# Will this change to a Trainium2 kernel pass its check?

The kernel runs 3 model parts in a row (vith, stable3, phimoe) on the 8 cores of one Trainium2 chip. It is written with Tile and Bass and kept as a source tree under src/, which a build step joins into one file. The check builds it, runs it in the instruction-level simulator with the race detector on, and compares the outputs with a reference. The source before the change passes.

## The change

~~~diff
--- a/src/common/sections.py
+++ b/src/common/sections.py
@@ -4,10 +4,7 @@
         "qkT P w_o w_up w_down own b_o b_down xo got mix mT h2 h2T x1 all2 hid0 hid1 part0 part1 part2 inbox y0 n1 nT row3 "
         "bcol rows4 angles raw3 w3 tmp3 alln hn w_o3 gates gates_f chosen chosen_b count route pick pick_g back gates_all "
         "chosen_all w_gate0 w_gate1 w_gate1b w_upm cs sn P3a0 P3a1 P3b0 P3b1 part3 y1 qkT3 qk3 v3 mix3 inbox3 mT3 rot turn "
-        "w_dn_b w_dn_a h hall y1b hid_rows sg hid4 hxT yx backs0 backs1 res inbox4 "
-    ).split(),
-    "phimoe_down": (
-        "backs0 backs1 inbox4 res y2 eye w_upm "
+        "w_dn_b w_dn_a h hall y1b hid_rows sg hid4 hxT yx backs0 backs1 res inbox4 y2 "
     ).split(),
 }
 def finished(k, name, a, d):
--- a/src/phimoe/finish.py
+++ b/src/phimoe/finish.py
@@ -14,6 +14,7 @@
     if i == 0:
         pe.wait_ge(s.r_b, 2 * GAIN)
         pe.wait_ge(s.r_m, GAIN)
+        dve.wait_ge(s.r_res, GAIN)
     pe.wait_ge(s.d_free, max(d - 1, 0))
     for r in range(8):
         op = pe.matmul(out, (T.backs0, T.backs1)[i][:, r, :], T.inbox4[:, r, :], start=r == 0, stop=r == 7)
--- a/src/phimoe/further.py
+++ b/src/phimoe/further.py
@@ -1,4 +1,3 @@
-import concourse.bass as bass
 from concourse.kernels.custom_comms import collective
 from src.common.softmax import multiply
 from src.common.types import ALL, BF, FN, OP
@@ -28,20 +27,24 @@
             multiply(k, experts.back_pieces(k, slot, i, c))
             sums = T.part4[:, i, c * 1024 : c * 1024 + 1024].rearrange("p (u n) -> p u n", u=2)
             k.dve.tensor_tensor(sums, slot[:], sums, OP.add)
-def add(k):
+def add(k, y2, out):
     nc, T = k.nc, k.t
     part, total = (nc.dram_tensor(n, [256, 2048], BF) for n in ("further_part", "further_total"))
     nc.sync.dma_start(out=part.rearrange("(i p) n -> p i n", i=2), in_=T.part4[:])
     collective(k.tc, "AllReduce", OP.add, ALL, ins=[part[:, :]], outs=[total[:, :]])
-    nc.sync.dma_start(out=T.extra[:], in_=total.rearrange("(i p) n -> p i n", i=2)[:, :, bass.ds(k.pid * 256, 256)])
-    k.dve.tensor_tensor(T.res[:], T.res[:], T.extra[:], OP.add)
-def passes(k, count, n=1):
+    for i in range(2):
+        rows = slice(128 * i, 128 * i + 128)
+        nc.sync.dma_start(out=T.part4[:, i], in_=total[rows, :])
+        nc.sync.dma_start(out=T.extra[:], in_=y2[i][:, :])
+        k.dve.tensor_tensor(T.extra[:], T.extra[:], T.part4[:, i], OP.add)
+        nc.sync.dma_start(out=out[rows, :], in_=T.extra[:], cond=k.pid == 0)
+def passes(k, count, y2, out, n=1):
     with k.tc.If(count > n * SLOTS, preferred_fallthrough_block=False):
         if n == 1:
             k.dve.memset(k.t.part4[:], 0.0)
         one(k)
         if n < PASSES - 1:
-            passes(k, count, n + 1)
+            passes(k, count, y2, out, n + 1)
         if n == 1:
-            add(k)
+            add(k, y2, out)
 
--- a/src/phimoe/order.py
+++ b/src/phimoe/order.py
@@ -4,21 +4,21 @@
 def first_pass(k, a, d, y1b):
     experts.clear(k)
     a, d = experts.gather(k, a, d)
-    a = held = experts.gates(k, a, d)
-    for h in range(2):
-        a = stable3_finish.fold_rows(k, 1, h, a)
-    stable3_finish.send_second(k, y1b, a)
-    d = experts.hidden(k, d, held)
+    a = experts.gates(k, a, d)
+    d = experts.hidden(k, d, a)
     warm.keep_d(k, d, some(k), 3)
     a = experts.units(k, a, d)
     warm.keep_d(k, d, some(k), 3)
     a, d = experts.down(k, a, d)
     finish.send_experts(k, a, d)
+    for h in range(2):
+        a = stable3_finish.fold_rows(k, 1, h, a)
+    stable3_finish.send_second(k, y1b, a)
     return a, d
 def some(k):
     return k.t.w_upm[:, 0].rearrange("p b n -> p (b n)")[:, :512]
 def output(k, a, d, y2):
-    warm.keep_d(k, d, some(k), 12)
+    warm.keep_d(k, d, some(k), 14)
     for i in range(2):
         d = finish.combine(k, i, d)
         finish.send_output(k, i, d, y2)
--- a/src/phimoe/plan.py
+++ b/src/phimoe/plan.py
@@ -33,8 +33,8 @@
     "y2": (199552, (128, 2, 256), BF, 8, 9),
     "part4": (143360, (128, 2, 2048), BF, 8, 9),
     "yx2": (151552, (128, 2048), BF, 8, 9),
-    "extra": (155648, (128, 2, 256), BF, 8, 9),
-    "back2": (156672, (128, 256), BF, 8, 9),
+    "extra": (155648, (128, 2048), BF, 8, 9),
+    "back2": (159744, (128, 256), BF, 8, 9),
 }
 EARLY = ["g_p", "b_p", "gates", "gates_all"]
 FIRST = [f"gate0{i}" for i in range(PIECES)] + [f"gate1{i}" for i in range(PIECES - 2)]
--- a/src/schedule.py
+++ b/src/schedule.py
@@ -1,4 +1,4 @@
-from src.common.exchange import GAIN, PAIR_GAIN, SENT
+from src.common.exchange import PAIR_GAIN, SENT
 from src.common.sections import finished
 from src.common.types import BF
 from src.phimoe import further
@@ -8,7 +8,7 @@
 def settle(k):
     s, pool = k.s, k.pool
     vith_sends = (s.t_mix, 1), (s.t_h2, 3), (s.t_n, 2), (s.t_p0, 2), (s.t_p1, 2), (s.t_p2, 2)
-    other_sends = (s.t_q0, 4), (s.t_q1, 4), (s.t_h, 1), (s.t_m, 1), (s.t_y, 7), (s.t_cr, 3), (s.hello, 1)
+    other_sends = (s.t_q0, 4), (s.t_q1, 4), (s.t_h, 1), (s.t_m, 1), (s.t_y, 9), (s.t_cr, 3), (s.hello, 1)
     for sem, n in vith_sends + other_sends:
         pool.wait_ge(sem, SENT * n)
 def store(k, out, src):
@@ -16,37 +16,34 @@
 def store_rows(k, out, rows):
     store(k, out.rearrange("(a b) n -> b a n", b=16), rows[:, :].rearrange("(a b) n -> b a n", b=16))
 def run(k):
-    tc, nc, s, outs, counted = k.tc, k.nc, k.s, k.outs, k.t.count
+    tc, nc, s, outs = k.tc, k.nc, k.s, k.outs
     y0 = nc.dram_tensor("y0_all", [768, 1280], BF, addr_space="Shared")
+    y1 = [nc.dram_tensor(f"y1_{g}", [256, 2560], BF, addr_space="Shared") for g in range(2)]
     y2 = [nc.dram_tensor(f"y2_{i}", [128, 2048], BF, addr_space="Shared") for i in range(2)]
-    y1, y1b = (nc.dram_tensor(n, [256, 2560], BF, addr_space="Shared") for n in ("y1_first", "y1_second"))
-    done = {(s.r_y00, PAIR_GAIN): [y0[:, :]], (s.r_y01, PAIR_GAIN): [y0[:, :]], (s.r_res, GAIN): [k.t.res[:]]}
-    done |= {(s.r_y10, PAIR_GAIN): [y1[:, :]], (s.r_y11, PAIR_GAIN): [y1b[:, :]]}
-    done |= {(s.t_m, SENT): [y1[:, :], y1b[:, :]]}
+    done = {(s.r_y00, PAIR_GAIN): [y0[:, :]], (s.r_y01, PAIR_GAIN): [y0[:, :]]}
+    done |= {(s.r_y10, PAIR_GAIN): [y1[0][:, :]], (s.r_y11, PAIR_GAIN): [y1[1][:, :]]}
+    done |= {(s.t_m, SENT): [y[:, :] for y in y1]}
+    done |= {(s.r_y20, PAIR_GAIN): [y2[0][:, :]], (s.r_y21, PAIR_GAIN): [y2[1][:, :]]}
     with tc.tile_critical(name="main", done=done):
         a, d = vith.front(k)
         a, d = vith.attention(k, a, d)
         a, d = vith.owner(k, a, d)
         a, d = vith.mlp_groups(k, a, d)
         a, d = stable3.first(k, a, d, y0)
-        a, d = stable3.second(k, a, d, y1)
+        a, d = stable3.second(k, a, d, y1[0])
         k.sp.wait_ge(s.t_q1, 4 * SENT)
-        a, d = phimoe.first_pass(k, a, d, y1b)
+        a, d = phimoe.first_pass(k, a, d, y1[1])
+        a, d = phimoe.output(k, a, d, y2)
         settle(k)
         done |= finished(k, "main", a, d)
     store_rows(k, outs[0], y0)
-    store_rows(k, outs[1][:256, :], y1)
-    (count,) = nc.values_load_multi_w_load_instructions(
-        counted[0:1, 0:1], min_val=0, max_val=256, skip_runtime_bounds_check_because="a count of 256 tokens", bass_reorder=False
-    )[1]
-    further.passes(k, count)
-    store_rows(k, outs[1][256:, :], y1b)
-    done = {(s.r_y20, PAIR_GAIN): [y2[0][:, :]], (s.r_y21, PAIR_GAIN): [y2[1][:, :]]}
-    with tc.tile_critical(name="phimoe_down", done=done):
-        a, d = phimoe.output(k, 0, 0, y2)
-        k.pool.wait_ge(s.t_y, 9 * SENT)
-        done |= finished(k, "phimoe_down", a, d)
+    for g in range(2):
+        store_rows(k, outs[1][256 * g : 256 * g + 256, :], y1[g])
     for i in range(2):
         store_rows(k, outs[2][128 * i : 128 * i + 128, :], y2[i])
+    (count,) = nc.values_load_multi_w_load_instructions(
+        k.t.count[0:1, 0:1], min_val=0, max_val=256, skip_runtime_bounds_check_because="a count of 256 tokens", bass_reorder=False
+    )[1]
+    further.passes(k, count, y2, outs[2])
     k.close.close()
 
~~~

## Review

The diff resizes extra to (128, 2048) at 155648 and moves back2 to 159744 in src/phimoe/plan.py. Which tiles, offsets and lifetimes does that plan list around those bytes?

~~~text
$ cat -n src/phimoe/plan.py | sed -n '1,75p'
1	from concourse import mybir
2	from src.common.types import BF, F32
3	from src.phimoe.config import PIECES
4	TENSORS = {
5	    "gates": (8352, (128, 2, 2), BF, 0, 8),
6	    "gates_all": (8896, (128, 2, 16), BF, 0, 8),
7	    "chosen_all": (8960, (128, 2, 16), BF, 4, 8),
8	    "gates_f": (11808, (128, 4), F32, 4, 8),
9	    "chosen": (11840, (128, 4), F32, 4, 8),
10	    "chosen_b": (11872, (128, 4), BF, 4, 8),
11	    "count": (11904, (128, 1), mybir.dt.int32, 4, 8),
12	    "route": (11936, (128, 72), F32, 4, 8),
13	    "pick": (12224, (128, 2, 128), BF, 4, 8),
14	    "pick_g": (12736, (128, 2, 128), BF, 4, 8),
15	    "back": (13248, (128, 256), BF, 4, 8),
16	    "w_gate0": (75776, (128, 16, 448), BF, 3, 8),
17	    "w_gate1": (90112, (128, 12, 448), BF, 3, 8),
18	    "w_gate1b": (100864, (128, 4, 448), BF, 4, 8),
19	    "w_upm": (104448, (128, 2, 16, 448), BF, 4, 8),
20	    "w_dn_b": (62720, (128, 3, 2048), BF, 7, 8),
21	    "w_dn_a": (31744, (128, 4, 2048), BF, 8, 8),
22	    "h": (58624, (64, 2048), BF, 7, 7),
23	    "hall": (190336, (128, 2, 2048), BF, 7, 8),
24	    "hid_rows": (4768, (128, 512), BF, 8, 8),
25	    "sg": (48128, (128, 448), F32, 8, 8),
26	    "hid4": (29696, (128, 4, 128), BF, 8, 8),
27	    "hxT": (25600, (128, 16, 128), BF, 8, 8),
28	    "yx": (165376, (128, 2048), BF, 9, 9),
29	    "backs0": (50944, (128, 8, 128), BF, 6, 9),
30	    "backs1": (162816, (128, 8, 128), BF, 6, 9),
31	    "inbox4": (200576, (128, 8, 256), BF, 8, 9),
32	    "res": (198528, (128, 2, 256), BF, 7, 9),
33	    "y2": (199552, (128, 2, 256), BF, 8, 9),
34	    "part4": (143360, (128, 2, 2048), BF, 8, 9),
35	    "yx2": (151552, (128, 2048), BF, 8, 9),
36	    "extra": (155648, (128, 2, 256), BF, 8, 9),
37	    "back2": (156672, (128, 256), BF, 8, 9),
38	}
39	EARLY = ["g_p", "b_p", "gates", "gates_all"]
40	FIRST = [f"gate0{i}" for i in range(PIECES)] + [f"gate1{i}" for i in range(PIECES - 2)]
41	MIDDLE = [f"gate1{i}" for i in range(PIECES - 2, PIECES)] + [f"up{x}{i}" for i in range(2) for x in range(2)]
42	MIDDLE_B = [f"up{x}{i}" for i in range(2, PIECES) for x in range(2)]
43	LATE_B = [f"dn1{j}" for j in range(3)]
44	LATE_A = [f"dn0{j}{h}" for j in range(3) for h in range(2)] + ["dn03", "dn13"]
~~~

Lines 34 to 37 of src/phimoe/plan.py put part4 at 143360, yx2 at 151552 and extra at 155648; the enlarged extra ends at 155648 + 4096 = 159744, where back2 now starts, and backs1 starts at 162816. The diff also moves stable3_finish.fold_rows behind finish.send_experts. Which tiles does it read, and on which semaphores does it wait?

~~~text
$ cat -n src/stable3/finish.py | sed -n '1,60p'
1	from src.common.exchange import GAIN, credit, push
2	from src.common.fold import chunk, sums
3	def fold_rows(k, g, h, a):
4	    s, T, pe, act, rows, slot = k.s, k.t, k.pe, k.act, slice(32 + 32 * g, 64 + 32 * g), k.pa[a % 2]
5	    pe.wait_ge((s.r_in2, s.r_in3)[h], 2 * GAIN * (g + 1))
6	    pe.wait_ge(s.a_free, max(a - 1, 0))
7	    sums(k, slot, T.inbox3, 1280 * h, 320, last=False)
8	    for c in range(4):
9	        op = pe.matmul(slot[chunk(c), 0, :320], T.eye[:96, rows], T.y0[:, 320 * c : 320 * c + 320], start=False, stop=True)
10	    op.then_inc(s.a_full, 1)
11	    act.wait_ge(s.a_full, a + 1)
12	    for c in range(4):
13	        lo = 1280 * h + 320 * c
14	        op = act.copy((T.y1, T.y1b)[g][rows, lo : lo + 320], slot[chunk(c), 0, :320])
15	    op.then_inc(s.a_free, 1)
16	    return a + 1
17	def give_credit(k, after_a):
18	    k.pool.wait_ge(k.s.a_free, after_a)
19	    credit(k, k.s.cr2)
20	def send_first(k, y1, after_a):
21	    k.pool.wait_ge(k.s.a_free, after_a)
22	    dst = y1[:, :].rearrange("(i r p) n -> i r p n", i=2, r=8)
23	    push(k, dst, k.t.y1[32:64, :], k.s.r_y10, k.s.t_y, repeat="R (i p) n -> S i R p n", sizes={"i": 2})
24	def send_second(k, y1, after_a):
25	    k.pool.wait_ge(k.s.a_free, after_a)
26	    dst = y1[:, :].rearrange("(i r p) n -> i r p n", i=2, r=8)
27	    push(k, dst, k.t.y1b[64:96, :], k.s.r_y11, k.s.t_y, repeat="R (i p) n -> S i R p n", sizes={"i": 2})
~~~

The look at src/phimoe/plan.py gave the offsets inside that plan but no tile of other stages. Since fold_rows now runs after the experts, which stable3 tiles lie in bytes that phimoe tiles use?

~~~text
$ cat -n src/stable3/plan.py | sed -n '1,60p'
1	from src.common.types import BF, F32
2	TENSORS = {
3	    "row3": (9856, (128, 2, 480), BF, 2, 7),
4	    "bcol": (11776, (128, 20, 32), BF, 0, 2),
5	    "cs": (15616, (128, 4, 20), BF, 0, 7),
6	    "sn": (15776, (128, 4, 20), BF, 0, 7),
7	    "angles": (15936, (128, 2, 4, 10), BF, 0, 7),
8	    "raw3": (101376, (128, 3, 2, 10, 320), BF, 0, 3),
9	    "w3": (31744, (128, 10, 3, 320), BF, 2, 7),
10	    "tmp3": (195456, (128, 2, 960), F32, 2, 3),
11	    "alln": (190336, (128, 2, 8, 10, 32), BF, 4, 6),
12	    "hn": (200576, (128, 10, 512), BF, 4, 7),
13	    "w_o3": (16384, (128, 3, 2560), BF, 5, 7),
14	    "P3a0": (53504, (128, 2, 384), BF, 5, 7),
15	    "P3a1": (55040, (128, 2, 384), BF, 5, 7),
16	    "P3b0": (56576, (128, 2, 512), BF, 5, 7),
17	    "P3b1": (186496, (128, 2, 512), BF, 6, 7),
18	    "qkT3": (133120, (128, 8, 512), BF, 5, 7),
19	    "qk3": (141312, (128, 4, 8, 128), BF, 5, 7),
20	    "v3": (149504, (128, 4, 4, 81), BF, 5, 7),
21	    "part3": (152576, (128, 2, 2560), BF, 6, 7),
22	    "y1": (178816, (96, 2560), BF, 7, 9),
23	    "y1b": (20480, (96, 2560), BF, 8, 8),
24	    "mix3": (4768, (128, 4, 384), BF, 4, 7),
25	    "inbox3": (165376, (128, 2, 2560), BF, 5, 8),
26	    "mT3": (175616, (128, 2, 3, 128), BF, 5, 7),
27	    "rot": (210816, (128, 2, 8, 20), F32, 5, 7),
28	    "turn": (2848, (128, 2, 8, 20), F32, 5, 7),
29	}
30	SMALL = ["g_s", "b_s", "cos", "sin"]
31	EARLY = ["q0", "q1", "k0", "k1", "v0", "v1"]
32	LATE = ["w_o30", "w_o31", "w_o32"]
~~~

Lines 7 and 9 of src/stable3/finish.py read T.inbox3, T.eye and T.y0; line 25 of src/stable3/plan.py puts inbox3 at 165376, 2 x 2560 x 2 = 10240 bytes long, and line 28 of src/phimoe/plan.py puts yx at 165376 too. Hazard one: yx may be written before the moved fold. Hazard two: y1b or y0 may share bytes with expert tiles. Hazard three: a_full counts or credits may block. Which engine writes yx, and where?

~~~text
$ cat -n src/phimoe/experts.py | sed -n '56,130p'
56	        yield slot[:, u, :], T.back2[:, i * 128 : i * 128 + 128], T.yx2[:, lo : lo + 512], True, True
57	def landed(k, last):
58	    for n in range(N[last] - 3, N[last] + 1):
59	        k.pe.wait_ge(k.s.ld[n % 16], 16 * (n // 16 + 1))
60	def ring(k, q, a, d):
61	    s = k.s
62	    return ((k.act, s.a_free, s.a_full, a, k.pa[a % 2]), (k.dve, s.d_free, s.d_full, d, k.pd[d % 2]))[q % 2]
63	def gather(k, a, d):
64	    s = k.s
65	    k.pe.wait_ge(s.r_h, GAIN)
66	    for q in range(4):
67	        eng, free, full, n, slot = ring(k, q, a, d)
68	        k.pe.wait_ge(free, max(n - 1, 0))
69	        multiply(k, gather_pieces(k, slot, q)).then_inc(full, 1)
70	        eng.wait_ge(full, n + 1)
71	        gathered(k, eng, slot, q).then_inc(free, 1)
72	        a, d = a + (q % 2 == 0), d + q % 2
73	    return a, d
74	def clear(k):
75	    k.dve.memset(k.t.hid_rows[:, UNITS:], 0.0)
76	    k.dve.memset(k.t.hid4[:64, 3, 64:], 0.0)
77	def gates(k, a, d):
78	    s, T, pe, act, slot = k.s, k.t, k.pe, k.act, k.pa[a % 2]
79	    landed(k, "up17")
80	    for q, (free, n) in enumerate(((s.a_free, a - 1), (s.d_free, d - 1), (s.a_free, a), (s.d_free, d))):
81	        pe.wait_ge(free, n)
82	        op = multiply(k, unit_pieces(k, slot, "gate", range(4 * q, 4 * q + 4)))
83	    op.then_inc(s.a_full, 1)
84	    act.wait_ge(s.a_full, a + 1)
85	    act.activation(T.sg[:], slot[:, 0, :UNITS], FN.Silu).then_inc(s.a_free, 1)
86	    return a + 1
87	def hidden(k, d, after_a):
88	    s, T, pe, dve = k.s, k.t, k.pe, k.dve
89	    pe.wait_ge(s.d_free, max(d - 1, 0))
90	    multiply(k, unit_pieces(k, k.pd[d % 2], "up")).then_inc(s.d_full, 1)
91	    dve.wait_ge(s.a_free, after_a)
92	    dve.wait_ge(s.d_full, d + 1)
93	    dve.tensor_tensor(T.hid_rows[:, :UNITS], T.sg[:], k.pd[d % 2][:, 0, :UNITS], OP.mult).then_inc(s.d_free, 1)
94	    return d + 1
95	def units(k, a, after_d):
96	    s = k.s
97	    k.pe.wait_ge(s.d_free, after_d)
98	    k.pe.wait_ge(s.a_free, max(a - 1, 0))
99	    flip_units(k, k.pa[a % 2]).then_inc(s.a_full, 1)
100	    k.act.wait_ge(s.a_full, a + 1)
101	    flipped_units(k, k.act.copy, k.pa[a % 2]).then_inc(s.a_free, 1)
102	    return a + 1
103	def down(k, a, d):
104	    landed(k, "dn13")
105	    k.pe.wait_ge(k.s.a_free, a)
106	    for c in range(4):
107	        eng, free, full, n, slot = ring(k, c, a, d)
108	        k.pe.wait_ge(free, max(n - 1, 0))
109	        multiply(k, down_pieces(k, slot, c)).then_inc(full, 1)
110	        eng.wait_ge(full, n + 1)
111	        (eng.copy if c % 2 == 0 else eng.tensor_copy)(k.t.yx[:, c * 512 : c * 512 + 512], slot[:, 0, :]).then_inc(free, 1)
112	        a, d = a + (c % 2 == 0), d + c % 2
113	    return a, d
~~~

Lines 108 to 111 of src/phimoe/experts.py show yx written by the engines of ring, act for even c and dve for odd c, over 4 x 512 columns, which is 4096 bytes at 165376, the first bytes of inbox3. This comes before the moved fold. Who writes inbox3, and which lines in src/ increment or wait on r_in2 and r_in3?

~~~text
$ grep -rnE 'inbox3|r_in2|r_in3|\byx\b|stable3_finish\.|give_credit|cr2' src
src/stable3/order.py:99:            finish.give_credit(k, a)
src/stable3/plan.py:25:    "inbox3": (165376, (128, 2, 2560), BF, 5, 8),
src/stable3/finish.py:5:    pe.wait_ge((s.r_in2, s.r_in3)[h], 2 * GAIN * (g + 1))
src/stable3/finish.py:7:    sums(k, slot, T.inbox3, 1280 * h, 320, last=False)
src/stable3/finish.py:17:def give_credit(k, after_a):
src/stable3/finish.py:19:    credit(k, k.s.cr2)
src/stable3/out_proj.py:42:        k.pool.wait_ge(s.cr2, GAIN)
src/stable3/out_proj.py:45:    scatter_tile(k, T.inbox3[:, i % 2, cols], T.part3[:, i % 2, cols], (s.r_in2, s.r_in3)[h], (s.t_q0, s.t_q1)[i % 2])
src/common/sections.py:6:        "chosen_all w_gate0 w_gate1 w_gate1b w_upm cs sn P3a0 P3a1 P3b0 P3b1 part3 y1 qkT3 qk3 v3 mix3 inbox3 mT3 rot turn "
src/common/sections.py:7:        "w_dn_b w_dn_a h hall y1b hid_rows sg hid4 hxT yx backs0 backs1 res inbox4 "
src/common/sems.py:14:    "r_in0", "r_in1", "r_in2", "r_in3", "r_m",
src/common/sems.py:19:    "cr0", "cr2", "hello",
src/vith/order.py:120:    finish.give_credit(k, g, d)
src/vith/finish.py:14:def give_credit(k, g, after_d):
src/phimoe/experts.py:111:        (eng.copy if c % 2 == 0 else eng.tensor_copy)(k.t.yx[:, c * 512 : c * 512 + 512], slot[:, 0, :]).then_inc(free, 1)
src/phimoe/order.py:9:        a = stable3_finish.fold_rows(k, 1, h, a)
src/phimoe/order.py:10:    stable3_finish.send_second(k, y1b, a)
src/phimoe/plan.py:28:    "yx": (165376, (128, 2048), BF, 9, 9),
src/phimoe/finish.py:10:    push(k, k.t.inbox4[:], k.t.yx[:], k.s.r_m, k.s.t_m, rearrange="R p (S n) -> S p R n", sizes={"S": 8})
~~~

The lines of src/phimoe/experts.py did not show how a tile of two plans at one address is guarded. Where does src/ place the plan's tiles, and which functions or names handle the last two numbers of each entry?

~~~text
$ grep -rnE 'TENSORS|alloc|release|def |race' src/common
src/common/flip.py:2:def blocks(slot, n, width):
src/common/flip.py:4:def flip(k, out, src, rows, js, n):
src/common/norm.py:2:def part(k, n, x, rows, width, quarters):
src/common/norm.py:7:def root(k, n, rows, last):
src/common/norm.py:18:def center(k, n, x, rows, out):
src/common/warm.py:1:def start(k, count):
src/common/warm.py:6:def keep_d(k, d, data, count):
src/common/warm.py:10:def table(k, fn):
src/common/arena.py:2:from src.common.consts import TENSORS as CONSTS
src/common/arena.py:3:from src.phimoe.plan import TENSORS as PHIMOE
src/common/arena.py:4:from src.stable3.plan import TENSORS as STABLE3
src/common/arena.py:5:from src.vith.plan import TENSORS as VITH
src/common/arena.py:8:def size(shape, dtype):
src/common/arena.py:13:def check_plan():
src/common/arena.py:19:def place(k):
src/common/arena.py:25:        setattr(k.t, name, nc.alloc_sbuf_tensor_at(name, list(shape), dtype, offset=BASE + offset))
src/common/arena.py:26:    k.pa, k.pd = ([nc.alloc_psum_tensor(f"{r}{i}", [128, 2, 512], mybir.dt.float32) for i in range(2)] for r in ("pa", "pd"))
src/common/sections.py:13:def finished(k, name, a, d):
src/common/stream.py:7:def load(k, name, dst, src, window=16, **how):
src/common/consts.py:3:TENSORS = {
src/common/consts.py:20:def make(k):
src/common/consts.py:37:def make_sel(k):
src/common/consts.py:47:def col(k, name, j, rows=slice(0, 128)):
src/common/fold.py:2:def chunk(c):
src/common/fold.py:4:def sums(k, slot, inbox, lo, width, last=True):
src/common/fold.py:10:def fold(k, d, inbox, lo, width, recv, arrivals, add, out):
src/common/exchange.py:5:def hello(k):
src/common/exchange.py:7:def push(k, dst, src, recv, sent, **pattern):
src/common/exchange.py:9:def scatter_tile(k, inbox, part, recv, sent):
src/common/exchange.py:11:def credit(k, sem):
src/common/softmax.py:2:def multiply(k, pieces):
src/common/softmax.py:6:def neg_max(k, d, pieces, scores, out, axis):
src/common/softmax.py:13:def lift(k, d, after, blocks, sources, moved, out):
src/common/softmax.py:22:def exp_scores(k, a, pieces, moves):
src/common/softmax.py:31:def weigh(k, d, n, sums, count, out):
src/common/kernel.py:5:def open_kernel(tc, ins, outs):
src/common/kernel.py:9:    k.s = SimpleNamespace(**{n: tc.alloc_semaphore(n) for n in NAMES})
src/common/kernel.py:10:    k.s.ld = [tc.alloc_semaphore(f"ld{i}") for i in range(16)]
~~~

Line 45 of src/stable3/out_proj.py sends into T.inbox3 and line 5 of src/stable3/finish.py is the listed wait on r_in2 and r_in3; line 25 of src/common/arena.py places tiles at BASE plus offset. Does check_plan refuse overlaps, and does it see the moved fold?

~~~text
$ cat -n src/common/arena.py | sed -n '1,30p'
1	from concourse import mybir
2	from src.common.consts import TENSORS as CONSTS
3	from src.phimoe.plan import TENSORS as PHIMOE
4	from src.stable3.plan import TENSORS as STABLE3
5	from src.vith.plan import TENSORS as VITH
6	BASE, END = 16640, 229344
7	TABLE = {**CONSTS, **VITH, **STABLE3, **PHIMOE}
8	def size(shape, dtype):
9	    n = mybir.dt.size(dtype)
10	    for d in shape[1:]:
11	        n *= d
12	    return n
13	def check_plan():
14	    rows = [(o, o + size(sh, dt), a, b, n) for n, (o, sh, dt, a, b) in TABLE.items()]
15	    for i, (lo, hi, a, b, n) in enumerate(rows):
16	        assert lo % 32 == 0 and BASE + hi <= END, (n, lo, hi)
17	        for lo2, hi2, a2, b2, m in rows[:i]:
18	            assert hi <= lo2 or hi2 <= lo or b < a2 or b2 < a, f"{n} {lo}-{hi} phases {a}-{b} and {m} {lo2}-{hi2} phases {a2}-{b2}"
19	def place(k):
20	    check_plan()
21	    nc = k.nc
22	    k.close.enter_context(nc.sbuf_tensor("arena", [128, END - BASE], mybir.dt.uint8))
23	    k.t = type("Tensors", (), {})()
24	    for name, (offset, shape, dtype, _, _) in TABLE.items():
25	        setattr(k.t, name, nc.alloc_sbuf_tensor_at(name, list(shape), dtype, offset=BASE + offset))
26	    k.pa, k.pd = ([nc.alloc_psum_tensor(f"{r}{i}", [128, 2, 512], mybir.dt.float32) for i in range(2)] for r in ("pa", "pd"))
~~~

The look at src/common/sections.py and its neighbours listed sums in src/common/fold.py line 4. Which bytes of inbox3 does sums read for h = 0 and h = 1?

~~~text
$ cat -n src/common/fold.py | sed -n '1,30p'
1	from src.common.types import OP
2	def chunk(c):
3	    return slice(32 * c, 32 * c + 32)
4	def sums(k, slot, inbox, lo, width, last=True):
5	    for i in range(2):
6	        for c in range(4):
7	            cols = slice(lo + c * width, lo + c * width + width)
8	            op = k.pe.matmul(slot[chunk(c), 0, :width], k.t.sel[:, i, :], inbox[:, i, cols], start=i == 0, stop=i == 1 and last)
9	    return op
10	def fold(k, d, inbox, lo, width, recv, arrivals, add, out):
11	    s, pe, dve, slot = k.s, k.pe, k.dve, k.pd[d % 2]
12	    pe.wait_ge(recv, arrivals)
13	    pe.wait_ge(s.d_free, max(d - 1, 0))
14	    sums(k, slot, inbox, lo, width).then_inc(s.d_full, 1)
15	    dve.wait_ge(s.d_full, d + 1)
16	    for c in range(4):
17	        op = dve.tensor_tensor(out(c), slot[chunk(c), 0, :width], add(c), OP.add)
18	    op.then_inc(s.d_free, 1)
19	    return d + 1
~~~

Line 45 of src/stable3/out_proj.py sends T.part3 into T.inbox3 with r_in2 or r_in3. Which waits precede these sends?

~~~text
$ cat -n src/stable3/out_proj.py | sed -n '15,50p'
15	def project(k, i, c, n, after_a):
16	    s, T, pe = k.s, k.t, k.pe
17	    eng, free, full, ps = ((k.act, s.a_free, s.a_full, k.pa), (k.dve, s.d_free, s.d_full, k.pd))[c % 2]
18	    ps, sent = ps[n % 2], (s.t_q0, s.t_q1)[i % 2]
19	    if c == 0:
20	        pe.wait_ge(s.a_free, after_a)
21	        pe.wait_ge(s.cst, 5)
22	        for w in ("w_o30", "w_o31", "w_o32"):
23	            pe.wait_ge(s.ld[N[w] % 16], 16 * (N[w] // 16 + 1))
24	    pe.wait_ge(free, max(n - 1, 0))
25	    for u in range(2):
26	        lo = c * 640 + u * 320
27	        for j in range(3):
28	            op = pe.matmul(ps[:, u, :320], T.mT3[:, i % 2, j, :], T.w_o3[:, j, lo : lo + 320], start=j == 0, stop=j == 2)
29	    op.then_inc(full, 1)
30	    eng.wait_ge(full, n + 1)
31	    if i >= 2:
32	        eng.wait_ge(sent, 2 * SENT)
33	    out = T.part3[:, i % 2, c * 640 : c * 640 + 640].rearrange("p (u n) -> p u n", u=2)
34	    (eng.copy if eng is k.act else eng.tensor_copy)(out, ps[:, :, :320]).then_inc(free, 1)
35	    return n + 1
36	def send(k, i, h, after_a, after_d):
37	    s, T = k.s, k.t
38	    cols = slice(h * 1280, h * 1280 + 1280)
39	    if i == 1 and h == 1:
40	        k.pool.wait_ge(s.hn, 4)
41	    if i == 2 and h == 0:
42	        k.pool.wait_ge(s.cr2, GAIN)
43	    k.pool.wait_ge(s.a_free, after_a)
44	    k.pool.wait_ge(s.d_free, after_d)
45	    scatter_tile(k, T.inbox3[:, i % 2, cols], T.part3[:, i % 2, cols], (s.r_in2, s.r_in3)[h], (s.t_q0, s.t_q1)[i % 2])
~~~

The sends of src/stable3/out_proj.py are called from the stable3 order, where line 99 of src/stable3/order.py also gives the credit. Where does the second pass end, and does anything there wait for the arrivals of the second round in inbox3?

~~~text
$ cat -n src/stable3/order.py | sed -n '60,130p'
60	    a, d = chunk(k, t, 1, a, d, flipped)
61	    a = weighed = weights(k, u, a, lifted)
62	    a, d = chunk(k, t, 2, a, d, flipped)
63	    d = mixed = attend.values(k, u, d, weighed)
64	    a, d = chunk(k, t, 3, a, d, flipped)
65	    a = flipped = out_proj.flip_mix(k, u, a, mixed)
66	    for c in range(4):
67	        a, d = chunk(k, u, c, a, d, flipped)
68	        if t == 0 and c == 1:
69	            qkv.order_tokens(k, 1)
70	    return a, d
71	def first(k, a, d, y0):
72	    held = a
73	    def fold(a, d):
74	        d = vith_order.fold(k, 1, d)
75	        vith_finish.norm_group(k, 8, 1, d)
76	        return a, d
77	    def tokens(a, d):
78	        return a, vith_finish.flip_group(k, 8, 1, d)
79	    def down(i):
80	        def part(a, d):
81	            a, d = mlp.down(k, 2, i, a, d, held)
82	            mlp.send(k, 2, i, a, d)
83	            return a, d
84	        return part
85	    a, d = pair(k, 0, a, d, v=fold, weights=down(0), values=tokens, mix=down(1))
86	    d = vith_order.fold(k, 2, d)
87	    phimoe_load.late_b(k, d)
88	    k.pool.wait_ge(k.s.d_free, d)
89	    for u, n in ((1, 2), (0, 1)):
90	        vith_finish.send_rows(k, y0, u, n)
91	    route.send(k)
92	    return a, d
93	def second(k, a, d, y1):
94	    rows = []
95	    def fold(a, d):
96	        a = finish.fold_rows(k, 0, len(rows), a)
97	        rows.append(a)
98	        if len(rows) == 2:
99	            finish.give_credit(k, a)
100	            phimoe_finish.send_input(k, a)
101	        return a, d
102	    def norm(a, d):
103	        phimoe_norm.root(k, 9, rows)
104	        return a, d
105	    def send(a, d):
106	        phimoe_norm.send(k, 9)
107	        return a, d
108	    a, d = pair(k, 2, a, d, qk=fold, scores=fold, weights=norm, values=send)
109	    finish.send_first(k, y1, rows[1])
110	    return a, d
~~~

Line 10 of src/phimoe/finish.py pushes T.yx into inbox4, and the changed first_pass places the fold after send_experts. Which engines wait for which counts between the yx copies and the fold?

~~~text
$ cat -n src/phimoe/finish.py | sed -n '1,45p'
1	from src.common.exchange import GAIN, push
2	from src.common.types import OP
3	from src.phimoe.config import ROWS
4	def send_input(k, after_a):
5	    k.pool.wait_ge(k.s.a_free, after_a)
6	    push(k, k.t.res[:], k.t.y1[ROWS, :2048], k.s.r_res, k.s.t_y, rearrange="R (i p) (S n) -> S (R p) i n", sizes={"i": 2, "S": 8})
7	def send_experts(k, after_a, after_d):
8	    k.pool.wait_ge(k.s.a_free, after_a)
9	    k.pool.wait_ge(k.s.d_free, after_d)
10	    push(k, k.t.inbox4[:], k.t.yx[:], k.s.r_m, k.s.t_m, rearrange="R p (S n) -> S p R n", sizes={"S": 8})
11	def combine(k, i, d):
12	    s, T, pe, dve = k.s, k.t, k.pe, k.dve
13	    out = k.pd[d % 2][:, 0, :256]
14	    if i == 0:
15	        pe.wait_ge(s.r_b, 2 * GAIN)
16	        pe.wait_ge(s.r_m, GAIN)
17	    pe.wait_ge(s.d_free, max(d - 1, 0))
18	    for r in range(8):
19	        op = pe.matmul(out, (T.backs0, T.backs1)[i][:, r, :], T.inbox4[:, r, :], start=r == 0, stop=r == 7)
20	    op.then_inc(s.d_full, 1)
21	    dve.wait_ge(s.d_full, d + 1)
22	    dve.tensor_tensor(T.y2[:, i], out, T.res[:, i], OP.add).then_inc(s.d_free, 1)
23	    return d + 1
24	def send_output(k, i, after_d, y2):
25	    k.pool.wait_ge(k.s.d_free, after_d)
26	    dst = y2[i][:, :].rearrange("p (r n) -> p r n", r=8)
27	    push(k, dst, k.t.y2[:, i], (k.s.r_y20, k.s.r_y21)[i], k.s.t_y, repeat="R p n -> S p R n")
~~~

Lines 8 and 9 of src/phimoe/finish.py put the waits for the yx copies on pool, and lines 5 and 6 of src/stable3/finish.py make pe wait only on the arrivals and on a_free at a - 1, so the copy of chunk 2 (columns 1024 to 1535) is not waited for by pe. Line 18 of src/common/arena.py compares byte ranges and declared phases, not instruction order. Does the simulator report such overlapping accesses of two tensor names as a race, or as a stale read?

~~~text
$ grep -rnE '[Rr]ace (condition|detect)|race_detect|[Uu]ninitialized|stale|RaceDetect|another tensor' lib/concourse
(library or docs, not printed)
~~~

The list for lib/concourse did not settle how a stale read of another tensor is named. Is the moved fold reported, and under which name?

## Verdict

1. The change moves both group-1 fold_rows behind experts.down and send_experts; it also merges the output section and enlarges extra.
2. Before, the fold preceded down. Its pe wait for r_in2 and r_in3 at 4 * GAIN (stable3/finish.py:5) and the later pe, act and dve waits stood ahead of yx.
3. inbox3 begins at 165376 (stable3/plan.py:25), and yx begins there with 4096 bytes (phimoe/plan.py:28). check_plan (arena.py:13-18) compares declared phases 5-8 and 9-9, not instruction order, so it does not refuse.
4. Now experts.py:111 copies yx over columns 0 to 2047 of inbox3's first half before the fold. In the lines read, down waits for the weights and for free and full counts, not for r_in2 or r_in3; the remote arrivals of stable3/out_proj.py:45 are awaited in the later fold. Arrival and copy likely have no order.
5. The fold's pe wait on a_free is a - 1, which leaves the act copy of chunk 2 (columns 1024 to 1535) unawaited, while h = 0 reads columns 0 to 1279. Lines 8 and 9 of phimoe/finish.py make pool wait, not pe. Even when ordered, the sums would be wrong.
6. extra ends at 159744, where back2 starts; both end before backs1 at 162816, so plan.py closes this.
7. Open: the rewritten further.add, the merged section's releases, y0's place, and whether the detector names a stale read first. The race weighs most.

Forecast: data race.

## The check

~~~text
tile_stack_vith_stable3_phimoe.py: 45 modules, 1682 lines
E   concourse.bass_interp.WorkerRaceCondition: Worker process crashed during simulation: 1 (exit code 1), 2 (exit code 1), 3 (exit code 1), 4 (exit code 1), 5 (exit code 1), 6 (exit code 1), 7 (exit code 1)
E   Worker 1 raised bass_rust.RaceCondition: Multi-core race on timed_kernel/yx_192: prior op issued by core 0, current op issued by core 0 (detected on core 0)
E   WRITE(timed_kernel/yx_192) without proper synchronization with prior op WRITE(timed_kernel/inbox3_165) that updates r_in2 to 54, but this WRITE only waited on r_in2 >= 32.
E   Prior Instruction I-2811 :  PL RemoteDMABroadcastHostgenTriggerAnt wait:S[d_free]>=57 out=[dt.bfloat16@timed_kernel/inbox3_165_set:[[5120, 128], [1, 1280]]] in=[dt.bfloat16@timed_kernel/part3_161_set:[[5120, 128], [1, 1280]]] contiguous_bytes=2560 remote_sem=128 remote_sem_name=r_in2 local_sem_update=SyncUpdate(sync_type='semaphore', id=151, ant_name='t_q0', update_mode='sem-add-imm', update_value=16, update_reg=None) src_stride_d=4194304 src_stride_i=262144 src_stride_j=0 dst_stride_s=4194304 dst_stride_i=262144 dst_stride_j=0 dim_i=16 dim_j=1 dst_shared=False cce=0 cce_dtype=0 replica_group_size=8 port_peer_only=False  layer=timed_kernel
E   Current Instruction I-3117 : ACT TensorCopy wait:S[a_full]>=105 out=[dt.bfloat16@timed_kernel/yx_192_set:[[2048, 128], [1, 512]]] in=[dt.float32@pa0_set:[[1024, 128], [1, 512]]]  update:S[a_free]++1 layer=timed_kernel
E   Prior WRITE AP: PhysicalAccessPattern(ap=[[5120, 16], [1, 1280]], offset=0, dtype=dt.bfloat16, dynamic_ap_info=None, memref='timed_kernel/inbox3_165', memsetref='timed_kernel/inbox3_165_set', shape_register=None, bass_ap=None)
E   Current WRITE AP: PhysicalAccessPattern(ap=[[2048, 128], [1, 512]], offset=0, dtype=dt.bfloat16, dynamic_ap_info=None, memref='timed_kernel/yx_192', memsetref='timed_kernel/yx_192_set', shape_register=None, bass_ap=None)
E   Shadow view of prior WRITE:102
E   Shadow view of current WRITE:1965
E   Prior Instruction Traceback:
E     File "test_sim_stack_vith_stable3_phimoe.py", line 1161, in test_tile_stack_vith_stable3_phimoe
E       _rtest()
E     File "test_sim_stack_vith_stable3_phimoe.py", line 867, in test_tile_stack_vith_stable3_phimoe
E       _ret = tile_stack_vith_stable3_phimoe_kernel(tc, ins, outs)
E     File "src/main.py:13, in tile_stack_vith_stable3_phimoe_kernel
E       schedule__run(common_kernel__open_kernel(tc, ins, outs))
E     File "src/schedule.py:33, in schedule__run
E       a, d = stable3_order__second(k, a, d, y1[0])
E     File "src/stable3/order.py:108, in stable3_order__second
E       a, d = stable3_order__pair(k, 2, a, d, qk=fold, scores=fold, weights=norm, values=send)
E     File "src/stable3/order.py:60, in stable3_order__pair
E       a, d = stable3_order__chunk(k, t, 1, a, d, flipped)
E     File "src/stable3/order.py:16, in stable3_order__chunk
E       stable3_out_proj__send(k, i, c // 2, a, d)
E     File "src/stable3/out_proj.py:45, in stable3_out_proj__send
E       common_exchange__scatter_tile(k, T.inbox3[:, i % 2, cols], T.part3[:, i % 2, cols], (s.r_in2, s.r_in3)[h], (s.t_q0, s.t_q1)[i % 2])
E     File "src/common/exchange.py:10, in common_exchange__scatter_tile
E       common_exchange__push(k, inbox, part, recv, sent, rearrange="R (S p) n -> S (R p) n")
E     File "src/common/exchange.py:8, in common_exchange__push
E       k.pool.remote_dma_broadcast_einops(dst, src, recv, sent, **pattern)
E     File "concourse/bass.py", line 830, in remote_dma_broadcast_einops
E   Current Instruction Traceback:
E     File "test_sim_stack_vith_stable3_phimoe.py", line 1161, in test_tile_stack_vith_stable3_phimoe
E       _rtest()
E     File "test_sim_stack_vith_stable3_phimoe.py", line 867, in test_tile_stack_vith_stable3_phimoe
E       _ret = tile_stack_vith_stable3_phimoe_kernel(tc, ins, outs)
E     File "src/main.py:13, in tile_stack_vith_stable3_phimoe_kernel
E       schedule__run(common_kernel__open_kernel(tc, ins, outs))
E     File "src/schedule.py:35, in schedule__run
...
E     File "src/phimoe/experts.py:111, in phimoe_experts__down
E       (eng.copy if c % 2 == 0 else eng.tensor_copy)(k.t.yx[:, c * 512 : c * 512 + 512], slot[:, 0, :]).then_inc(free, 1)
E   caused by RuntimeError: in instruction I-3117: OpDebugInfo(OpDebugInfoData { op_name: None, tensorizer_id: None, filename: Some("tile_stack_vith_stable3_phimoe.py"), lineno: Some(442), bass_funcname: Some("phimoe_experts__down"), kernel_name: Some("test_tile_stack_vith_stable3_phimoe:timed_kernel"), 
E   (The other workers' errors are in this exception's `raised`, and on stderr.)
1 failed
~~~

## Finding the cause

The run printed a race of WRITE on yx against the remote WRITE on inbox3 (r_in2 to 54, waited 32), as item 4 of the verdict had it. A fix may move yx to bytes that are dead. Which vith tiles and phases lie between 133120 and 143360, where phimoe/plan.py lists nothing?

~~~text
$ cat -n src/vith/plan.py | sed -n '1,60p'
1	from src.common.types import BF, F32
2	TENSORS = {
3	    "b_qkv": (2848, (1, 3, 160), BF, 0, 0),
4	    "row_qkv": (3808, (1, 3, 160), BF, 0, 0),
5	    "hT": (16384, (128, 10, 768), BF, 0, 0),
6	    "xn": (31744, (128, 2, 1280), BF, 0, 0),
7	    "w_raw": (44544, (128, 3, 10, 160), BF, 0, 0),
8	    "w_qkv": (54144, (128, 3, 10, 160), BF, 0, 0),
9	    "xs": (190336, (128, 6, 1280), BF, 0, 0),
10	    "qk": (36864, (128, 6, 4, 128), BF, 0, 1),
11	    "v": (63744, (128, 6, 2, 81), BF, 0, 1),
12	    "qkT": (65696, (128, 4, 768), BF, 0, 1),
13	    "P": (16384, (128, 2, 6, 768), BF, 1, 1),
14	    "w_o": (75776, (128, 10, 1280), BF, 0, 2),
15	    "w_up": (139776, (128, 10, 640), BF, 0, 4),
16	    "w_down": (152576, (128, 5, 1280), BF, 0, 5),
17	    "own": (165376, (96, 1280), BF, 0, 2),
18	    "b_o": (205696, (96, 1280), BF, 0, 2),
19	    "b_down": (208256, (96, 1280), BF, 0, 3),
20	    "xo": (190336, (96, 1280), F32, 1, 2),
21	    "got": (167936, (96, 8, 160), BF, 1, 2),
22	    "mix": (170496, (128, 6, 160), BF, 1, 2),
23	    "mT": (172416, (128, 10, 96), BF, 2, 2),
24	    "h2": (174336, (96, 1280), BF, 2, 2),
25	    "h2T": (176896, (128, 3, 10, 2, 16), BF, 2, 4),
26	    "x1": (178816, (96, 1280), F32, 2, 6),
27	    "all2": (16384, (128, 3, 8, 10, 2, 16), BF, 2, 4),
28	    "hid0": (50944, (128, 5, 256), BF, 3, 5),
29	    "hid1": (53504, (128, 5, 256), BF, 3, 4),
30	    "part0": (56064, (128, 1280), BF, 3, 4),
31	    "part1": (58624, (128, 1280), BF, 3, 6),
32	    "part2": (61184, (128, 1280), BF, 3, 6),
33	    "inbox": (64256, (128, 2, 2, 1280), BF, 3, 6),
34	    "y0": (183936, (96, 1280), BF, 3, 8),
35	    "n1": (186496, (96, 1280), BF, 3, 5),
36	    "nT": (189056, (128, 2, 10, 32), BF, 3, 6),
37	}
38	FIRST = ["x0", "x1", "g_a", "b_a", "w_k", "w_v", "b_k", "b_v", "x2", "x3", "x4", "x5", "b_q", "w_q"]
39	SECOND = [f"own{t}" for t in range(6)] + ["g_m", "b_m", "b_up", "b_o", "b_down"]
40	W_O = ["w_o0", "w_o1"]
41	THIRD = ["w_up", "w_down"]
~~~

The run's output did not show the constant tiles; the moved fold still reads T.eye and T.sel. Where do the constants lie, and until which phase?

~~~text
$ cat -n src/common/consts.py | sed -n '1,36p'
1	from src.common.types import AX, BF, EPS, F32, NEG, OP
2	COLS = {"g_a": (0, 10), "b_a": (10, 10), "g_m": (20, 10), "b_m": (30, 10), "b_up": (40, 5), "g_s": (45, 20), "b_s": (65, 20), "g_p": (85, 16), "b_p": (101, 16)}
3	TENSORS = {
4	    "eye": (0, (128, 128), BF, 0, 8),
5	    "low": (256, (128, 128), BF, 0, 8),
6	    "lowT": (512, (128, 128), BF, 0, 8),
7	    "one_row": (768, (1, 128), BF, 0, 8),
8	    "rows4": (13760, (128, 128), BF, 0, 8),
9	    "sel": (1024, (128, 2, 32), BF, 0, 8),
10	    "cols": (1152, (128, 117), BF, 0, 8),
11	    "colf": (1408, (128, 117), F32, 0, 8),
12	    "eps": (1888, (128, 2), F32, 0, 8),
13	    "st": (1920, (128, 3, 4, 6), F32, 0, 8),
14	    "mv": (2208, (128, 3, 8), F32, 0, 8),
15	    "rcp": (2304, (128, 2, 8), F32, 0, 8),
16	    "upper": (7840, (128, 128), BF, 0, 8),
17	    "one_all": (8096, (128, 128), BF, 0, 8),
18	    "zero": (8384, (128, 128), F32, 0, 0),
19	}
20	def make(k):
21	    t, s, dve, pool = k.t, k.s, k.dve, k.pool
22	    pool.memset(t.zero[:], 0.0).then_inc(s.cst, 1)
23	    pool.wait_ge(s.cst, 1)
24	    pool.affine_select(t.eye[:], t.zero[:], pattern=[[-1, 128]], compare_op=OP.not_equal, fill=1.0, base=0, channel_multiplier=1).then_inc(s.cst, 1)
25	    pool.affine_select(t.low[:], t.zero[:], pattern=[[-1, 128]], compare_op=OP.is_ge, fill=NEG, base=0, channel_multiplier=1)
26	    pool.affine_select(t.lowT[:], t.zero[:], pattern=[[1, 128]], compare_op=OP.is_ge, fill=NEG, base=0, channel_multiplier=-1)
27	    pool.memset(t.qk[:], 1.0).then_inc(s.cst, 1)
28	    pool.affine_select(t.upper[:], t.zero[:], pattern=[[-1, 128]], compare_op=OP.is_ge, fill=1.0, base=0, channel_multiplier=1)
29	    pool.memset(t.one_all[:], 1.0).then_inc(s.cst, 1)
30	    dve.memset(t.eps[:, 0:1], EPS)
31	    dve.memset(t.eps[:, 1:2], -0.5)
32	    dve.memset(t.one_row[:], 1.0)
33	    dve.memset(t.sel[:], 0.0)
34	    dve.memset(t.rows4[:], 0.0)
35	    dve.memset(t.bcol[:], 0.0)
36	    dve.memset(t.v[:, :, :, 80:81], 1.0).then_inc(s.cst_d, 1)
~~~

Lines 18 and 19 of src/stable3/plan.py put qkT3 at 133120 and qk3 at 141312, declared through phase 7. Which engines write or read qkT3 and hn, the latter lying under inbox4 at 200576?

~~~text
$ grep -rnE '\bqkT3\b|\bhn\b|\bqk3\b' src
src/stable3/plan.py:12:    "hn": (200576, (128, 10, 512), BF, 4, 7),
src/stable3/plan.py:18:    "qkT3": (133120, (128, 8, 512), BF, 5, 7),
src/stable3/plan.py:19:    "qk3": (141312, (128, 4, 8, 128), BF, 5, 7),
src/stable3/out_proj.py:40:        k.pool.wait_ge(s.hn, 4)
src/stable3/attend.py:16:        pieces.append((ps[:, x, :n], tile(T.qkT3, h, i), T.qkT3[:, HEADS + h, :n], True, False))
src/stable3/attend.py:18:    return neg_max(k, d, pieces, ps[:, :, :n], T.qk3[:, i, 2 * b : 2 * b + 2, 80], AX.X)
src/stable3/attend.py:21:    return lift(k, d, max(scored, d - 1), flat, [T.qk3[:, i, h, :] for h in range(HEADS)], flat, T.qkT3[:, :HEADS, i * 128 : i * 128 + 128])
src/stable3/attend.py:29:            pieces.append((ps[:, x, j * 128 : j * 128 + 128], tile(T.qkT3, HEADS + h, j), tile(T.qkT3, h, i), True, j < i))
src/stable3/qkv.py:13:        k.pool.tensor_copy(T.hn[:, :, t * 128 : t * 128 + 128].rearrange("p j (r q) -> p j r q", r=8), src).then_inc(s.hn, 1)
src/stable3/qkv.py:25:    pool.memset(T.qk3[:, :, :HEADS, 80:82].bitcast(I32), 0)
src/stable3/qkv.py:26:    pool.memset(T.qk3[:, :, HEADS:, 80:82].bitcast(I32), ONE)
src/stable3/qkv.py:27:    pool.memset(T.qk3[:, :, :, 82:].bitcast(I32), 0).then_inc(k.s.cst_d, 1)
src/stable3/qkv.py:32:        pe.wait_ge(s.hn, t + 1)
src/stable3/qkv.py:36:        tokens = T.hn[:, j, t * 128 : t * 128 + 128]
src/stable3/qkv.py:51:        rot, rest = (x.rearrange("p (s h) e -> p s h e", s=2) for x in (T.rot[:, t % 2], T.qk3[:, t]))
src/stable3/qkv.py:66:    dve.tensor_tensor(T.qk3[:, t, :, :20], turn[:, 0], turn[:, 1], OP.add).then_inc(s.rp, 1)
src/stable3/qkv.py:73:        op = k.pe.transpose(out[:, i, :], T.qk3[:, t, i, :], T.eye[:])
src/stable3/qkv.py:76:    k.act.copy(T.qkT3[:, :, t * 128 : t * 128 + 128], out).then_inc(s.a_free, 1)
src/common/sections.py:5:        "bcol rows4 angles raw3 w3 tmp3 alln hn w_o3 gates gates_f chosen chosen_b count route pick pick_g back gates_all "
src/common/sections.py:6:        "chosen_all w_gate0 w_gate1 w_gate1b w_upm cs sn P3a0 P3a1 P3b0 P3b1 part3 y1 qkT3 qk3 v3 mix3 inbox3 mT3 rot turn "
src/common/sems.py:10:    "hn",
~~~

The printed traceback runs through src/stable3/order.py lines 108 and 60. In what order do the last pair's attention, out_proj sends and the h send of values run, since send_experts now precedes the arrival wait?

~~~text
$ cat -n src/stable3/order.py | sed -n '1,70p'
1	from src.common import warm
2	from src.common.exchange import SENT
3	from src.common.types import FN
4	from src.phimoe import finish as phimoe_finish
5	from src.phimoe import load as phimoe_load
6	from src.phimoe import norm as phimoe_norm
7	from src.phimoe import route
8	from src.stable3 import attend, finish, out_proj, qkv
9	from src.vith import finish as vith_finish
10	from src.vith import mlp
11	from src.vith import order as vith_order
12	def chunk(k, i, c, a, d, held):
13	    if c % 2 == 0:
14	        return out_proj.project(k, i, c, a, held), d
15	    d = out_proj.project(k, i, c, d, held)
16	    out_proj.send(k, i, c // 2, a, d)
17	    return a, d
18	def scores(k, i, a, d, cols):
19	    for b in range(2):
20	        d = attend.row_max(k, i, b, d, cols)
21	    return d
22	def weights(k, i, a, lifted):
23	    for b in range(2):
24	        a = attend.weights(k, i, b, a, lifted)
25	    return a
26	def pair(k, t, a, d, **extra):
27	    u = t + 1
28	    def also(place, a, d):
29	        return extra[place](a, d) if place in extra else (a, d)
30	    a = qkv.project(k, "qk", t, a)
31	    rows = a
32	    a = qkv.project(k, "v", t, a)
33	    qkv.rotate(k, t, rows)
34	    d = also("v", a, d)[1]
35	    qkv.project(k, "qk", u, a + 1, range(5))
36	    cols = qkv.columns(k, t, a)
37	    if t == 0:
38	        warm.table(k, FN.Exp)
39	    a = rows = qkv.project(k, "qk", u, a + 1, range(5, 10))
40	    a, d = also("qk", a, d)
41	    d = scored = scores(k, t, a, d, cols)
42	    a, d = also("scores", a, d)
43	    a = qkv.project(k, "v", u, a)
44	    if t == 2:
45	        phimoe_load.late(k, a)
46	    qkv.rotate(k, u, rows)
47	    d = lifted = attend.lift_tile(k, t, d, scored)
48	    a = weighed = weights(k, t, a, lifted)
49	    a = cols = qkv.columns(k, u, a)
50	    a, d = also("weights", a, d)
51	    d = mixed = attend.values(k, t, d, weighed)
52	    a, d = also("values", a, d)
53	    d = scored = scores(k, u, a, d, cols)
54	    a = flipped = out_proj.flip_mix(k, t, a, mixed)
55	    a, d = also("mix", a, d)
56	    a, d = chunk(k, t, 0, a, d, flipped)
57	    d = lifted = attend.lift_tile(k, u, d, scored)
58	    if t == 0:
59	        k.act.wait_ge(k.s.t_p0, 2 * SENT)
60	    a, d = chunk(k, t, 1, a, d, flipped)
61	    a = weighed = weights(k, u, a, lifted)
62	    a, d = chunk(k, t, 2, a, d, flipped)
63	    d = mixed = attend.values(k, u, d, weighed)
64	    a, d = chunk(k, t, 3, a, d, flipped)
65	    a = flipped = out_proj.flip_mix(k, u, a, mixed)
66	    for c in range(4):
67	        a, d = chunk(k, u, c, a, d, flipped)
68	        if t == 0 and c == 1:
69	            qkv.order_tokens(k, 1)
70	    return a, d
~~~

Lines 43 and 52 of src/stable3/order.py place the v projection, which reads hn, before the values hook that sends h; qkT3 is read by attention before the last out_proj chunks, and the vith plan leaves 133120 to 137216 free after phase 5. inbox4 shares bytes with hn. Which counts does phimoe_norm.send await before h goes out?

~~~text
$ cat -n src/phimoe/norm.py | sed -n '1,50p'
1	from src.common import norm
2	from src.common.exchange import SENT, push
3	from src.phimoe.config import ROWS
4	def root(k, n, after_a):
5	    for c in range(4):
6	        k.dve.wait_ge(k.s.a_free, after_a[c // 2])
7	        last = norm.part(k, n, k.t.y1[ROWS, :2048], ROWS, 2048, [c])
8	    norm.root(k, n, ROWS, last)
9	def send(k, n):
10	    for sem in (k.s.t_p1, k.s.t_p2):
11	        k.dve.wait_ge(sem, 2 * SENT)
12	    norm.center(k, n, k.t.y1[ROWS, :2048], ROWS, k.t.h[ROWS, :])
13	    k.pool.wait_ge(k.s.n_xn, n + 1)
14	    push(k, k.t.hall[:], k.t.h[ROWS, :], k.s.r_h, k.s.t_h, repeat="R (i p) n -> S (R p) i n", sizes={"i": 2})
~~~

The grep showed qkv.py lines 32 to 36 reading hn with pe and lines 66 to 76 moving qk3 to qkT3. Which later wait covers the last of these hn reads?

~~~text
$ cat -n src/stable3/qkv.py | sed -n '20,78p'
20	        half = slice(h * 10, h * 10 + 10)
21	        pool.tensor_copy(T.cs[:, :, half], T.angles[:, 0])
22	        pool.tensor_scalar(T.sn[:, :, half], T.angles[:, 1], 2.0 * h - 1.0, None, OP.mult)
23	    pool.wait_ge(k.s.a_full, after_a)
24	    pool.memset(T.v3[:, :, :, 80:81], 1.0)
25	    pool.memset(T.qk3[:, :, :HEADS, 80:82].bitcast(I32), 0)
26	    pool.memset(T.qk3[:, :, HEADS:, 80:82].bitcast(I32), ONE)
27	    pool.memset(T.qk3[:, :, :, 82:].bitcast(I32), 0).then_inc(k.s.cst_d, 1)
28	def project(k, part, t, n, js=range(KT)):
29	    s, T, pe, act = k.s, k.t, k.pe, k.act
30	    slot, parts = k.pa[n % 2], {"qk": (0, 1), "v": (2,)}[part]
31	    if js[0] == 0:
32	        pe.wait_ge(s.hn, t + 1)
33	        pe.wait_ge(s.cb_d, 10)
34	        pe.wait_ge(s.a_free, max(n - 1, 0))
35	    for j in js:
36	        tokens = T.hn[:, j, t * 128 : t * 128 + 128]
37	        for u, x in enumerate(parts):
38	            pe.matmul(slot[:, u, :320], tokens, T.w3[:, j, x], start=j == 0, stop=False)
39	    if js[-1] < KT - 1:
40	        return n
41	    for u, x in enumerate(parts):
42	        op = pe.matmul(slot[:, u, :320], T.rows4[:], T.row3[:, :, x * 160 : x * 160 + 160], start=False, stop=True)
43	    op.then_inc(s.a_full, 1)
44	    act.wait_ge(s.cst_d, 3)
45	    act.wait_ge(s.a_full, n + 1)
46	    heads = slot[:, : len(parts), :320].rearrange("p s (h e) -> p s h e", e=80)
47	    if part == "v":
48	        act.copy(T.v3[:, t, :, :80], heads[:, 0]).then_inc(s.a_free, 1)
49	    else:
50	        act.wait_ge(s.rp, 2 * max(t - 1, 0))
51	        rot, rest = (x.rearrange("p (s h) e -> p s h e", s=2) for x in (T.rot[:, t % 2], T.qk3[:, t]))
52	        act.copy(rot, heads[:, :, :, :20])
53	        act.copy(rest[:, :, :, 20:80], heads[:, :, :, 20:]).then_inc(s.a_free, 1)
54	    return n + 1
55	def rotate(k, t, after_a):
56	    s, T, dve = k.s, k.t, k.dve
57	    cs, sn = (x[:, t, :].unsqueeze(1).to_broadcast([128, 8, 20]) for x in (T.cs, T.sn))
58	    rot, turn = T.rot[:, t % 2], T.turn
59	    dve.wait_ge(s.cst_d, 3)
60	    dve.wait_ge(s.a_free, after_a)
61	    dve.wait_ge(s.rp, 2 * t)
62	    dve.tensor_tensor(turn[:, 0], rot, cs, OP.mult)
63	    dve.tensor_tensor(turn[:, 1, :, :10], rot[:, :, 10:], sn[:, :, :10], OP.mult)
64	    dve.tensor_tensor(turn[:, 1, :, 10:], rot[:, :, :10], sn[:, :, 10:], OP.mult).then_inc(s.rp, 1)
65	    dve.wait_ge(s.rp, 2 * t + 1)
66	    dve.tensor_tensor(T.qk3[:, t, :, :20], turn[:, 0], turn[:, 1], OP.add).then_inc(s.rp, 1)
67	def columns(k, t, a):
68	    s, T = k.s, k.t
69	    out = blocks(k.pa[a % 2], 8, 128)
70	    k.pe.wait_ge(s.rp, 2 * t + 2)
71	    k.pe.wait_ge(s.a_free, max(a - 1, 0))
72	    for i in range(8):
73	        op = k.pe.transpose(out[:, i, :], T.qk3[:, t, i, :], T.eye[:])
74	    op.then_inc(s.a_full, 1)
75	    k.act.wait_ge(s.a_full, a + 1)
76	    k.act.copy(T.qkT3[:, :, t * 128 : t * 128 + 128], out).then_inc(s.a_free, 1)
77	    return a + 1
~~~

Line 13 of src/phimoe/norm.py makes h wait for dve's n_xn, and the values hook stands behind the v projection, so the hn reads likely precede any peer's send into inbox4. For yx, nothing in the four plans overlaps 133120 to 137216 in phases 8 and 9. Does moving yx there end the race on inbox3?

The message names the act copy into yx (src/phimoe/experts.py line 111) against the remote write into inbox3 (src/stable3/out_proj.py line 45), with r_in2 raised to 54 while only 32 was awaited. Both tiles start at 165376. The wait for 4 * GAIN on r_in2 stands in the group-1 fold_rows (src/stable3/finish.py line 5). The change to src/phimoe/order.py puts that fold behind experts.down and send_experts, so yx is written while the second round may still arrive and before it is folded. yx at phase 9 and inbox3 through phase 8 passed check_plan although their lives now overlap. The bytes from 133120 to 137216 belonged to qkT3 through phase 7, lie behind w_upm's end and before part4 at 143360, and are free here.

~~~diff
--- a/src/phimoe/plan.py
+++ b/src/phimoe/plan.py
@@ -25,7 +25,7 @@
     "sg": (48128, (128, 448), F32, 8, 8),
     "hid4": (29696, (128, 4, 128), BF, 8, 8),
     "hxT": (25600, (128, 16, 128), BF, 8, 8),
-    "yx": (165376, (128, 2048), BF, 9, 9),
+    "yx": (133120, (128, 2048), BF, 8, 9),
     "backs0": (50944, (128, 8, 128), BF, 6, 9),
     "backs1": (162816, (128, 8, 128), BF, 6, 9),
     "inbox4": (200576, (128, 8, 256), BF, 8, 9),
~~~

The race between yx and inbox3 should go away and the fold can stay behind send_experts. The check likely passes; the risk left is the rewritten further.add and accesses to y2 or the output after the merged section, which were not worked through.

~~~text
tile_stack_vith_stable3_phimoe.py: 45 modules, 1682 lines
Relative error of output 0 in the simulator: 3.509e-03
Relative error of output 1 in the simulator: 5.019e-03
Relative error of output 2 in the simulator: 6.047e-03
1 passed
~~~

## Why

In the changed kernel yx and inbox3 both start at 165376. The change to src/phimoe/order.py moved the group-1 fold_rows, where pe waits for r_in2 (h = 0) and r_in3 (h = 1) at 4 * GAIN, behind experts.down, which writes yx. The first run raised RaceCondition: the act write of yx against the remote write of inbox3, which updates r_in2 to 54 while only 32 was awaited. check_plan let it through, since the declared phases, 9-9 and 5-8, do not meet. Moving yx alone to 133120, with phases 8-9, passed with the fold still late.

With yx and inbox3 on the same bytes, writing yx before the fold's arrival wait raced; the source before the change, with the fold ahead of down, and the patched version, with separate bytes, both passed.

Read before the verdict: src/phimoe/plan.py:1-75, src/stable3/finish.py:1-60, src/stable3/plan.py:1-60, src/phimoe/experts.py:56-130, src/common/arena.py:1-30, src/common/fold.py:1-30, src/stable3/out_proj.py:15-50, src/stable3/order.py:60-130, src/phimoe/finish.py:1-45.
